# Will this change to a Trainium2 kernel pass its check?

The kernel runs 3 model parts in a row (lintf, moonenc, read2) on the 8 cores of one Trainium2 chip. It is written with Tile and Bass and kept as a source tree under src/, which a build step joins into one file. The check builds it, runs it in the instruction-level simulator with the race detector on, and compares the outputs with a reference. The source before the change passes.

## The change

~~~diff
--- a/src/lintf/merge.py
+++ b/src/lintf/merge.py
@@ -6,15 +6,14 @@
 from src.lintf.project import DONE
 from src.moonenc import config as MC
 from src.order import N
-ROWS, SUMS = (48, 96), (4, 2)
+ROWS, SUMS = (48, 96), (2, 4)
 PE, DV, AC = 4, 10, 4
 def halves(K, g):
     return [banks.bank(K.pairs, SUMS[g] + n)[: ROWS[g], :] for n in range(2)]
 def residual(K, g):
     pe, L, M, c, rows = K.pe, K.l, K.lm, K.c, ROWS[g]
     if g == 0:
-        pe.wait_ge(M.ac2, mix.AC)
-        pe.wait_ge(M.dv2, mix.DV)
+        pe.wait_ge(M.dv2, 2)
         for n in ("xo", "b_o"):
             pe.wait_ge(K.ring[N["l." + n] % RING], 16 * (N["l." + n] // RING + 1))
     else:
@@ -27,21 +26,24 @@
     pe, act, c = K.pe, K.act, K.c
     for n in ("l.b_mup", "m.g_a0", "m.g_m0", "m.g_a1", "m.g_m1"):
         pe.wait_ge(K.ring[N[n] % RING], 16 * (N[n] // RING + 1))
-    pe.wait_ge(K.lm.dv2, 2)
-    up, gains = banks.half(K.pairs, 2)[:, :8], banks.half(K.pairs, 3)[: MC.KP, :16]
+    up, gains = banks.half(K.pairs, 0)[:, :8], banks.half(K.pairs, 1)[: MC.KP, :16]
     vectors.turn(pe, c, up, C.VEC_UP, 1, 512, 4)
     vectors.turn(pe, c, gains, MC.VEC, 4, MC.D, MC.KB).then_inc(K.vec, 1)
     act.wait_ge(K.vec, 3)
     vectors.out(act, c.cols[:, C.B_UP : C.B_UP + 4], up, 1, 4).then_inc(K.vec, 1)
     vectors.out(act, c.cols[: MC.KP, MC.GAIN : MC.GAIN + 16], gains, 4, MC.KB).then_inc(K.vec, 1)
-def sums(K, g, n):
+def sums(K, g, n, part):
     pe, L, M = K.pe, K.l, K.lm
-    pe.wait_ge(M.land_mix[g], 16)
+    if n == part == 0:
+        pe.wait_ge(M.land_mix[g], 16)
     if g == n == 0:
-        for w in ("wo0", "wo1"):
-            pe.wait_ge(K.ring[N["l." + w] % RING], 16 * (N["l." + w] // RING + 1))
+        load = N[f"l.wo{part}"]
+        pe.wait_ge(K.ring[load % RING], 16 * (load // RING + 1))
     at = slice(512 * n, 512 * n + 512)
-    mm.chain(pe, halves(K, g)[n], [(L.mixA[:, r, : ROWS[g]], L.wo[:, r, at]) for r in range(8)], start=False).then_inc(M.pe3, 1)
+    pairs = [(L.mixA[:, r, : ROWS[g]], L.wo[:, r, at]) for r in range(4 * part, 4 * part + 4)]
+    last = mm.chain(pe, halves(K, g)[n], pairs, start=False, stop=part == 1)
+    if part:
+        last.then_inc(M.pe3, 1)
 def moments(K, g, n):
     dve, pool, L, M, rows, dv0 = K.dve, K.pool, K.l, K.lm, ROWS[g], g * DV
     st, mv = L.st[:rows, g], L.mv[:rows, g]
--- a/src/lintf/mix.py
+++ b/src/lintf/mix.py
@@ -4,7 +4,7 @@
 PE, DV, AC = 6, 5, 4
 TURNED_K = (range(3), range(3, 5))
 SLOTS = (range(3), range(3, 5))
-OUT, TURNED = (4, 6), (5, 7)
+SCORES, OUT, TURNED = (2, 4), (4, 6), (5, 7)
 def turned_k(K, g):
     pe, act, L, M = K.pe, K.act, K.l, K.lm
     tiles = TURNED_K[g]
@@ -19,20 +19,20 @@
     pe, L, M = K.pe, K.l, K.lm
     pe.wait_ge(M.dv1, DONE[g]["q"])
     if g:
-        pe.wait_ge(M.dv2, 2)
-        pe.wait_ge(K.vec, 5)
+        pe.wait_ge(M.dv2, DV)
+        pe.wait_ge(M.ac2, AC)
     for i in range(3):
         tok = slice((3 * g + i) * P, (3 * g + i + 1) * P)
         for h in range(2):
             rows = slice(64 * h, 64 * h + 64)
-            out = banks.bank(K.pairs, 2 + h)[:, i * P : (i + 1) * P]
+            out = banks.bank(K.pairs, SCORES[g] + h)[:, i * P : (i + 1) * P]
             m = pe.matmul(out, L.kT[rows, tok], L.qT[rows, tok], start=True, stop=True, skip_group_check=True)
             if i == 2:
                 m.then_inc(M.pe2, 1)
 def masked(K, g, h):
     dve, L, M = K.dve, K.l, K.lm
     dve.wait_ge(M.pe2, g * PE + 2 + h)
-    src = banks.bank(K.pairs, 2 + h)[:, : 3 * P].rearrange("p (i t) -> p i t", t=P)
+    src = banks.bank(K.pairs, SCORES[g] + h)[:, : 3 * P].rearrange("p (i t) -> p i t", t=P)
     mask = K.c.mask[:].unsqueeze(1).to_broadcast([P, 3, P])
     dve.tensor_tensor(L.A[:, h, 3 * g : 3 * g + 3, :], src, mask, OP.mult).then_inc(M.dv2, 1)
 def states(K, g):
--- a/src/lintf/mlp.py
+++ b/src/lintf/mlp.py
@@ -4,7 +4,7 @@
 from src.lintf import config as C
 from src.lintf import merge, mix
 from src.order import N
-DOWN = (7, 1, 7, 1, 7, 0)
+UP, DOWN = (2, 3, 6), (7, 1, 7, 1, 7, 0)
 def up(K, g):
     pe, act, L, M, c = K.pe, K.act, K.l, K.lm, K.c.cols
     i, n = C.PIECES[g // 2]
@@ -14,7 +14,7 @@
     rows = L.h2A[:, 1024 * i : 1024 * (i + n)].rearrange("p (s i j r) -> p j i s r", s=8, i=n, j=8)
     if g >= 2:
         pe.wait_ge(M.dv2 if g == 2 else M.hid, 2 * mix.DV if g == 2 else 2 * (g - 3) + 2)
-    acc = banks.bank(K.pairs, 4 + g % 3)
+    acc = banks.bank(K.pairs, UP[g % 3])
     for k in range(2):
         m = 2 * (g % 2) + k
         out = acc[:, k * n * P : (k + 1) * n * P].rearrange("p (i s r) -> p i s r", i=n, r=16)
@@ -44,6 +44,7 @@
 def send(K, p):
     pool, L, M = K.pool, K.l, K.lm
     i, n = C.SENDS[p]
+    pool.wait_ge(M.land_h3, 16)
     pool.wait_ge(M.pd, (i + n + 1) // 2)
     pool.wait_ge(M.pa, (i + n) // 2)
     dst, src = L.got[:, i : i + n, : C.NEXT], L.part[:, i : i + n, : C.NEXT]
--- a/src/lintf/program.py
+++ b/src/lintf/program.py
@@ -33,15 +33,15 @@
     project.elu_dve(K, 0, "q")
     project.v_out(K, 0)
     mix.scores(K, 0)
-    spin(0, 2)
+    merge.columns(K)
     for h in range(2):
         mix.masked(K, 0, h)
     mix.states(K, 0)
-    spin(0, 2)
+    spin(0, 1)
     mix.outputs(K, 0)
     mix.divided(K, 0)
     project.in_order(K)
-    spin(0, 5)
+    merge.residual(K, 0)
     mix.turned(K, 0)
 def crossed(K, spin):
     for n in "kq":
@@ -50,18 +50,18 @@
         project.elu_dve(K, 1, n)
     project.sums(K, 1, "v")
     project.v_out(K, 1)
-    merge.columns(K)
-    merge.residual(K, 0)
+    for n in range(2):
+        merge.sums(K, 0, n, 0)
     mix.turned_k(K, 1)
     mix.scores(K, 1)
     for h in range(2):
         mix.masked(K, 1, h)
     mix.states(K, 1)
-    merge.sums(K, 0, 0)
+    merge.sums(K, 0, 0, 1)
     merge.moments(K, 0, 0)
     mix.outputs(K, 1)
     mix.divided(K, 1)
-    merge.sums(K, 0, 1)
+    merge.sums(K, 0, 1, 1)
     mix.turned(K, 1)
     merge.moments(K, 0, 1)
     merge.normed(K, 0)
@@ -70,10 +70,11 @@
     merge.turned(K, 0)
     merge.spread(K, 0)
     K.act.preload_act_table(AF.Gelu_apprx_tanh)
-    spin(4, 4)
+    spin(6, 4)
 def last(K):
     for n in range(2):
-        merge.sums(K, 1, n)
+        for part in range(2):
+            merge.sums(K, 1, n, part)
         merge.moments(K, 1, n)
     for g in range(3):
         mlp.up(K, g)
--- a/src/lintf/project.py
+++ b/src/lintf/project.py
@@ -30,6 +30,7 @@
             pe.wait_ge(M.ac1, 9)
     else:
         pe.wait_ge(M.land_x, 16)
+        pe.wait_ge(K.vec, 5)
         if s == "v":
             pe.wait_ge(M.dv1, 28)
             pe.wait_ge(M.ac1, V[0])
--- a/src/order.py
+++ b/src/order.py
@@ -2,9 +2,9 @@
 REST = (
     "l.x0", "l.x1", "l.x2", "l.g_a", "l.b_a", "l.g_m", "l.b_m", "l.b_k", "l.b_q", "l.wk", "l.wq", "l.wv", "l.b_v", "l.wo0",
     "l.b_mup", "m.g_a0", "m.g_m0", "m.g_a1", "m.g_m1", "l.b_o", "l.b_mdown", "m.b_dn",
-    ("lm", "land_mix0", 16), ("lm", "out_mix0", 16), "l.wo1", "l.wu", "l.wd",
-    ("lm", "land_h1", 16), ("lm", "out_h0", 32), "r.tab0",
-    ("lm", "land_h3", 16), ("lm", "out_h1", 32), "m.wq0", "m.wk0", "m.wv0",
+    ("lm", "land_mix0", 16), ("lm", "out_mix0", 16), "l.wo1", "l.wu",
+    ("lm", "land_h1", 16), ("lm", "out_h0", 32), "l.wd",
+    ("lm", "land_h3", 16), ("lm", "out_h1", 32), "r.tab0", "m.wq0", "m.wk0", "m.wv0",
     ("lm", "land_p2", 16), ("lm", "out_p", 48), "m.wo0", "r.tab1",
     ("mm", "land_qkv0", 16), ("mm", "out_qkv0", 32), "m.up0", "m.b_up0", "m.dn0",
     ("mm", "land_mix0", 16), ("mm", "out_mix0", 16), "m.wq1", "m.wk1", "m.wv1", "r.tab2", ("mm", "peC", 3), "m.wo1", ("mm", "peC", 8), "m.up1", "m.b_up1",
~~~

## Review

The diff moves merge.columns and merge.residual inside src/lintf/program.py, drops or alters spin calls there, and renumbers banks. This look follows from those hunks: in which order do the phases run, and where do the helper calls come from?

~~~text
$ cat -n src/lintf/program.py | sed -n '1,80p'
1	from src.common import banks, exchange, warm
2	from src.common.names import AF
3	from src.lintf import merge, mix, mlp, norm1, project
4	from src.moonenc import program as moonenc
5	from src.moonenc.project import tables
6	from src.read2 import fill
7	from src.read2.config import WINDOWS
8	def start(K):
9	    K.c.make(K.pool, K.made)
10	    K.pool.memset(K.l.va[:], 1.0).then_inc(K.made, 1)
11	    K.pool.memset(K.l.state[:], 0.0).then_inc(K.made, 1)
12	    exchange.credit(K.pool, K.lm.ready, K.lm.out_ready)
13	    K.c.picker(K.nc, K.made)
14	    K.pe.wait_ge(K.made, 3)
15	def first(K, spin):
16	    norm1.rows(K)
17	    norm1.turns(K, 0)
18	    norm1.columns(K)
19	    spin(7, 3)
20	    norm1.turns(K, 1)
21	    norm1.turns(K, 2)
22	    spin(7, 2)
23	    norm1.out(K)
24	    project.sums(K, 0, "k", lambda: norm1.own_turns(K))
25	    norm1.own_out(K)
26	    norm1.own_spread(K)
27	    project.elu_act(K, 0, "k")
28	    project.sums(K, 0, "q")
29	    project.elu_dve(K, 0, "k")
30	    project.elu_act(K, 0, "q")
31	    mix.turned_k(K, 0)
32	    project.sums(K, 0, "v")
33	    project.elu_dve(K, 0, "q")
34	    project.v_out(K, 0)
35	    mix.scores(K, 0)
36	    spin(0, 2)
37	    for h in range(2):
38	        mix.masked(K, 0, h)
39	    mix.states(K, 0)
40	    spin(0, 2)
41	    mix.outputs(K, 0)
42	    mix.divided(K, 0)
43	    project.in_order(K)
44	    spin(0, 5)
45	    mix.turned(K, 0)
46	def crossed(K, spin):
47	    for n in "kq":
48	        project.sums(K, 1, n)
49	        project.elu_act(K, 1, n)
50	        project.elu_dve(K, 1, n)
51	    project.sums(K, 1, "v")
52	    project.v_out(K, 1)
53	    merge.columns(K)
54	    merge.residual(K, 0)
55	    mix.turned_k(K, 1)
56	    mix.scores(K, 1)
57	    for h in range(2):
58	        mix.masked(K, 1, h)
59	    mix.states(K, 1)
60	    merge.sums(K, 0, 0)
61	    merge.moments(K, 0, 0)
62	    mix.outputs(K, 1)
63	    mix.divided(K, 1)
64	    merge.sums(K, 0, 1)
65	    mix.turned(K, 1)
66	    merge.moments(K, 0, 1)
67	    merge.normed(K, 0)
68	    merge.residual(K, 1)
69	    spin(6, 5)
70	    merge.turned(K, 0)
71	    merge.spread(K, 0)
72	    K.act.preload_act_table(AF.Gelu_apprx_tanh)
73	    spin(4, 4)
74	def last(K):
75	    for n in range(2):
76	        merge.sums(K, 1, n)
77	        merge.moments(K, 1, n)
78	    for g in range(3):
79	        mlp.up(K, g)
80	        if g == 1:
~~~

Lines 35 to 57 show the old order: scores, spin(0, 2), masked, and merge.columns with merge.residual only after v_out in crossed. The merge hunks of the diff lead to src/lintf/merge.py: which banks, waits and increments do residual, columns, sums, moments and turned use?

~~~text
$ cat -n src/lintf/merge.py | sed -n '1,80p'
1	from src.common import banks, exchange, mm, norm, vectors
2	from src.common.names import AF, OP
3	from src.common.stream import RING
4	from src.lintf import config as C
5	from src.lintf import mix
6	from src.lintf.project import DONE
7	from src.moonenc import config as MC
8	from src.order import N
9	ROWS, SUMS = (48, 96), (4, 2)
10	PE, DV, AC = 4, 10, 4
11	def halves(K, g):
12	    return [banks.bank(K.pairs, SUMS[g] + n)[: ROWS[g], :] for n in range(2)]
13	def residual(K, g):
14	    pe, L, M, c, rows = K.pe, K.l, K.lm, K.c, ROWS[g]
15	    if g == 0:
16	        pe.wait_ge(M.ac2, mix.AC)
17	        pe.wait_ge(M.dv2, mix.DV)
18	        for n in ("xo", "b_o"):
19	            pe.wait_ge(K.ring[N["l." + n] % RING], 16 * (N["l." + n] // RING + 1))
20	    else:
21	        pe.wait_ge(M.dv2, mix.DV + 2)
22	    for n, out in enumerate(halves(K, g)):
23	        at = slice(512 * n, 512 * n + 512)
24	        pairs = [(c.ones[0:1, :rows], c.rows[C.ROW_O : C.ROW_O + 1, at]), (c.ident[:96, :rows], L.xo[:, at])]
25	        mm.chain(pe, out, pairs, stop=False)
26	def columns(K):
27	    pe, act, c = K.pe, K.act, K.c
28	    for n in ("l.b_mup", "m.g_a0", "m.g_m0", "m.g_a1", "m.g_m1"):
29	        pe.wait_ge(K.ring[N[n] % RING], 16 * (N[n] // RING + 1))
30	    pe.wait_ge(K.lm.dv2, 2)
31	    up, gains = banks.half(K.pairs, 2)[:, :8], banks.half(K.pairs, 3)[: MC.KP, :16]
32	    vectors.turn(pe, c, up, C.VEC_UP, 1, 512, 4)
33	    vectors.turn(pe, c, gains, MC.VEC, 4, MC.D, MC.KB).then_inc(K.vec, 1)
34	    act.wait_ge(K.vec, 3)
35	    vectors.out(act, c.cols[:, C.B_UP : C.B_UP + 4], up, 1, 4).then_inc(K.vec, 1)
36	    vectors.out(act, c.cols[: MC.KP, MC.GAIN : MC.GAIN + 16], gains, 4, MC.KB).then_inc(K.vec, 1)
37	def sums(K, g, n):
38	    pe, L, M = K.pe, K.l, K.lm
39	    pe.wait_ge(M.land_mix[g], 16)
40	    if g == n == 0:
41	        for w in ("wo0", "wo1"):
42	            pe.wait_ge(K.ring[N["l." + w] % RING], 16 * (N["l." + w] // RING + 1))
43	    at = slice(512 * n, 512 * n + 512)
44	    mm.chain(pe, halves(K, g)[n], [(L.mixA[:, r, : ROWS[g]], L.wo[:, r, at]) for r in range(8)], start=False).then_inc(M.pe3, 1)
45	def moments(K, g, n):
46	    dve, pool, L, M, rows, dv0 = K.dve, K.pool, K.l, K.lm, ROWS[g], g * DV
47	    st, mv = L.st[:rows, g], L.mv[:rows, g]
48	    dve.wait_ge(M.pe3, g * PE + 1 + n)
49	    last = norm.moments(dve, st[:, n : n + 1], halves(K, g)[n], 512)
50	    if n == 0:
51	        return
52	    last.then_inc(M.dv3, 1)
53	    dve.wait_ge(M.dv3, dv0 + 1)
54	    dve.bn_aggr(mv, st).then_inc(M.dv3, 1)
55	    dve.wait_ge(M.dv3, dv0 + 2)
56	    dve.tensor_scalar(mv[:, 1:2], mv[:, 1:2], C.EPS, None, OP.add).then_inc(M.dv3, 1)
57	    pool.wait_ge(M.dv3, dv0 + 3)
58	    norm.inverse(pool, L.rstd[:rows, g : g + 1], mv[:, 1:2], K.c.half[:rows]).then_inc(M.po3, 1)
59	def normed(K, g):
60	    dve, act, L, M, rows, dv0 = K.dve, K.act, K.l, K.lm, ROWS[g], g * DV
61	    half, mean, rstd, nmr = halves(K, g), L.mv[:rows, g, 0:1], L.rstd[:rows, g : g + 1], L.nmr[:rows, g : g + 1]
62	    dve.wait_ge(M.po3, g + 1)
63	    norm.minus(dve, nmr, mean, rstd).then_inc(M.dv3, 1)
64	    if g:
65	        for e in (dve, act):
66	            e.wait_ge(M.pe3, PE)
67	    norm.center(dve, L.xh2[:rows, :512], half[0], mean, rstd).then_inc(M.dv3, 1)
68	    act.wait_ge(M.dv3, dv0 + 4)
69	    norm.center_act(act, L.xh2[:rows, 512:], half[1], nmr, rstd).then_inc(M.ac3, 1)
70	def turned(K, g):
71	    pe, act, dve, L, M, c, rows = K.pe, K.act, K.dve, K.l, K.lm, K.c.cols, ROWS[g]
72	    pe.wait_ge(M.dv3, g * DV + 5)
73	    pe.wait_ge(M.ac3, g * AC + 1)
74	    if g == 0:
75	        pe.wait_ge(M.dv1, DONE[1]["q"])
76	    x = L.xh2[:rows].rearrange("p (c j) -> p j c", j=8)
77	    for n, blocks in enumerate((range(5), range(5, 8))):
78	        out = banks.half(K.pairs, n)
79	        mm.turn(pe, K.c.ident, [(out[:, (j % 5) * rows : (j % 5 + 1) * rows], x[:, j, :]) for j in blocks]).then_inc(M.pe3, 1)
80	    for j in range(8):
~~~

Lines 11 to 25 showed residual taking banks by SUMS, waiting on ac2 and dv2 for group 0; lines 30 to 36 showed columns waiting dv2 of 2 and passing vec 3 to 5. The mix hunk and mix.AC lead to src/lintf/mix.py: which banks do outputs, states, divided and turned use, and what increments dv2 and ac2?

~~~text
$ cat -n src/lintf/mix.py | sed -n '1,80p'
1	from src.common import banks, exchange, mm
2	from src.common.names import AF, OP, P
3	from src.lintf.project import DONE, V
4	PE, DV, AC = 6, 5, 4
5	TURNED_K = (range(3), range(3, 5))
6	SLOTS = (range(3), range(3, 5))
7	OUT, TURNED = (4, 6), (5, 7)
8	def turned_k(K, g):
9	    pe, act, L, M = K.pe, K.act, K.l, K.lm
10	    tiles = TURNED_K[g]
11	    out = banks.half(K.pairs, 7)
12	    pe.wait_ge(M.dv1, DONE[g]["k"])
13	    pe.wait_ge(*((M.ac2, AC) if g else (M.dv1, 25)))
14	    mm.turn(pe, K.c.ident, [(out[:, n * P : (n + 1) * P], L.kT[:, c * P : (c + 1) * P]) for n, c in enumerate(tiles)]).then_inc(M.pe2, 1)
15	    act.wait_ge(M.pe2, g * PE + 1)
16	    dst = L.ktok[:, tiles[0] : tiles[-1] + 1, :].rearrange("p c e -> p (c e)")
17	    act.activation(dst, out[:, : len(tiles) * P], AF.Copy).then_inc(M.ac2, 1)
18	def scores(K, g):
19	    pe, L, M = K.pe, K.l, K.lm
20	    pe.wait_ge(M.dv1, DONE[g]["q"])
21	    if g:
22	        pe.wait_ge(M.dv2, 2)
23	        pe.wait_ge(K.vec, 5)
24	    for i in range(3):
25	        tok = slice((3 * g + i) * P, (3 * g + i + 1) * P)
26	        for h in range(2):
27	            rows = slice(64 * h, 64 * h + 64)
28	            out = banks.bank(K.pairs, 2 + h)[:, i * P : (i + 1) * P]
29	            m = pe.matmul(out, L.kT[rows, tok], L.qT[rows, tok], start=True, stop=True, skip_group_check=True)
30	            if i == 2:
31	                m.then_inc(M.pe2, 1)
32	def masked(K, g, h):
33	    dve, L, M = K.dve, K.l, K.lm
34	    dve.wait_ge(M.pe2, g * PE + 2 + h)
35	    src = banks.bank(K.pairs, 2 + h)[:, : 3 * P].rearrange("p (i t) -> p i t", t=P)
36	    mask = K.c.mask[:].unsqueeze(1).to_broadcast([P, 3, P])
37	    dve.tensor_tensor(L.A[:, h, 3 * g : 3 * g + 3, :], src, mask, OP.mult).then_inc(M.dv2, 1)
38	def states(K, g):
39	    pe, act, L, M = K.pe, K.act, K.l, K.lm
40	    slots = SLOTS[g]
41	    act.wait_ge(K.made, 9)
42	    pe.wait_ge(M.ac2, g * AC + 1)
43	    pe.wait_ge(M.ac1, V[g])
44	    acc = banks.bank(K.pairs, 7)
45	    for s in slots:
46	        out = acc[:, (s - slots[0]) * 130 : (s - slots[0] + 1) * 130]
47	        last = mm.chain(pe, out, [(L.ktok[:, c, :], L.va[:, c].rearrange("p h e -> p (h e)")) for c in range(s + 1)])
48	    last.then_inc(M.pe2, 1)
49	    act.wait_ge(M.pe2, g * PE + 4)
50	    src = acc[:, : len(slots) * 130].rearrange("p (s e) -> p s e", e=130)
51	    for h in range(2):
52	        rows, cols = slice(64 * h, 64 * h + 64), slice(65 * h, 65 * h + 65)
53	        act.activation(L.state[rows, slots[0] : slots[-1] + 1, cols], src[rows, :, cols], AF.Copy).then_inc(M.ac2, 1)
54	def outputs(K, g):
55	    pe, L, M = K.pe, K.l, K.lm
56	    pe.wait_ge(M.dv2, g * DV + 2)
57	    pe.wait_ge(M.ac1, V[g])
58	    for i in range(3 * g, 3 * g + 3):
59	        tok = slice(i * P, (i + 1) * P)
60	        out = banks.bank(K.pairs, OUT[g])[:, (i % 3) * 130 : (i % 3 + 1) * 130]
61	        for h in range(2):
62	            last = mm.chain(pe, out[:, 65 * h : 65 * h + 65], [(L.A[:, h, i, :], L.va[:, i, h, :])], start=h == 0, stop=i == 0)
63	        if i in (1, 4):
64	            pe.wait_ge(M.ac2, g * AC + 3)
65	        if i:
66	            last = mm.chain(pe, out, [(L.qT[:, tok], L.state[:, i - 1, :])], start=False)
67	    last.then_inc(M.pe2, 1)
68	def divided(K, g):
69	    dve, L, M = K.dve, K.l, K.lm
70	    dve.wait_ge(M.pe2, g * PE + 5)
71	    tiles = slice(3 * g, 3 * g + 3)
72	    out = banks.bank(K.pairs, OUT[g])[:, :390].rearrange("p (i h e) -> p i h e", i=3, h=2)
73	    den = L.den[:, tiles, :]
74	    dve.tensor_scalar(den, out[:, :, :, 64], 1e-6, None, OP.add).then_inc(M.dv2, 1)
75	    dve.wait_ge(M.dv2, g * DV + 3)
76	    dve.reciprocal(den, den).then_inc(M.dv2, 1)
77	    dve.wait_ge(M.dv2, g * DV + 4)
78	    mix = L.mix[:, tiles, :].rearrange("p i (h e) -> p i h e", h=2)
79	    dve.tensor_tensor(mix, out[:, :, :, 0:64], den.unsqueeze(3).to_broadcast([P, 3, 2, 64]), OP.mult).then_inc(M.dv2, 1)
80	def turned(K, g):
~~~

Lines 31 to 36 of merge.py and 28 to 53 of mix.py showed that columns, once moved before masked, has its two act reads behind vec 3, while the shortened PE spin(0, 1) follows states, whose PE waits are on ac2 and ac1. The spin calls and banks.half in those lines lead here: where are spin, half and bank defined?

~~~text
$ grep -rnE 'def spin|spin =|import.*warm|warm\.|def half|def bank|def pair|K\.vec|spin\(|\.vec\b' src
src/schedule.py:24:    K.made, K.vec, K.end, K.end2, K.gone, K.gone2 = (tc.alloc_semaphore(n) for n in ("made", "vec", "end", "end2", "gone", "gone2"))
src/common/warm.py:2:def spin(pe, ident, bank, count):
src/common/banks.py:4:def bank(pairs, k):
src/common/banks.py:6:def half(pairs, k):
src/common/consts.py:12:        self.vec = z.put("vec", [P, 1024], BF)
src/common/vectors.py:3:    src = c.vec[at : at + n, :width].rearrange("v (p j) -> v j p", j=blocks)
src/moonenc/mlp.py:1:from src.common import banks, mm, warm
src/moonenc/mlp.py:26:    warm.spin(pe, K.c.ident, banks.bank(K.pairs, 1), 1)
src/moonenc/mlp.py:41:    warm.spin(pe, K.c.ident, banks.bank(K.pairs, 6), 2)
src/moonenc/project.py:11:    pool.tensor_scalar(c.turn[:, 0], c.turn_raw[:], C.SCALE, None, OP.mult).then_inc(M.vec, 1)
src/moonenc/project.py:12:    pool.tensor_copy(c.turn[:, 1], c.turn_raw[:]).then_inc(M.vec, 1)
src/moonenc/project.py:16:    pool.wait_ge(K.mm.vec, 2)
src/moonenc/loads.py:15:            out[f"m.{n}{l}"] = c.vec[row : row + 1, : C.D], ins[n][l : l + 1, :]
src/moonenc/attend.py:1:from src.common import banks, exchange, mm, softmax, warm
src/moonenc/attend.py:81:    def spin(count):
src/moonenc/attend.py:82:        warm.spin(K.pe, K.c.ident, banks.bank(K.pairs, 7), count)
src/moonenc/attend.py:87:    spin(3)
src/moonenc/attend.py:100:        spin(1)
src/moonenc/program.py:1:from src.common import banks, warm
src/moonenc/program.py:9:    K.pool.memset(K.m.hM[96:, 3, :], 1.0).then_inc(K.mm.vec, 1)
src/moonenc/program.py:11:        K.pool.wait_ge(K.mm.vec, 3 + n)
src/moonenc/program.py:12:        K.pool.memset(t[:], 0.0).then_inc(K.mm.vec, 1)
src/moonenc/program.py:15:    def spin(bank, count):
src/moonenc/program.py:16:        warm.spin(K.pe, K.c.ident, banks.bank(K.pairs, bank), count)
src/moonenc/program.py:19:    K.pool.sem_inc(T.vec, 1)
src/moonenc/program.py:21:        e.wait_ge(T.vec, 6)
src/moonenc/program.py:29:            spin(4, 2)
src/moonenc/program.py:32:            spin(4, 4)
src/moonenc/program.py:34:        spin(4, 2)
src/moonenc/program.py:39:            spin(0, 6)
src/moonenc/program.py:45:            spin(0, 2)
src/moonenc/program.py:50:            spin(0, 5)
src/moonenc/program.py:51:            mlp.merge(K, l, lambda: (late.window(K, LC.LATE_WINDOWS[3]), spin(0, 6)))
src/moonenc/program.py:56:            spin(0, 3)
src/moonenc/program.py:57:            mlp.merge(K, l, lambda: (fill.window(K, WINDOWS[3]), spin(0, 3), K.pe.wait_ge(K.lm.y, 3)))
src/read2/fill.py:11:    K.pool.sem_inc(K.mm.vec, 1)
src/read2/fill.py:13:        e.wait_ge(K.mm.vec, 7)
src/read2/program.py:1:from src.common import banks, warm
src/read2/program.py:5:    def spin(count):
src/read2/program.py:6:        warm.spin(K.pe, K.c.ident, banks.bank(K.pairs, 3), count)
(69 lines in all)
~~~

The result placed spin at src/common/warm.py:2 and half and bank at src/common/banks.py:4-6, but did not show their bodies. Hazards to settle: spin(0, 1) against the act reads of bank 0; columns against the earlier readers of halves 0 and 1; residual's banks 2 and 3 against group 1 projection sums; ring order; land_h3. Which columns and how many rows does spin write?

~~~text
$ cat -n src/common/warm.py | sed -n '1,20p'
1	from src.common.names import P
2	def spin(pe, ident, bank, count):
3	    out = bank.rearrange("p (n c) -> p n c", c=P)
4	    rhs = ident[:].unsqueeze(1).to_broadcast([P, 4, P])
5	    for _ in range(count):
6	        pe.matmul(out, ident[:], rhs, start=True, stop=True)
~~~

The bodies of bank and half at src/common/banks.py:4-6 were not shown by the earlier result, though merge.columns uses half and spin uses bank. This look follows from those two line numbers: does half 0 share its bytes with bank 0, and does half 1 share its bytes with bank 1?

~~~text
$ cat -n src/common/banks.py | sed -n '1,20p'
1	from src.common.names import BF, F32, P
2	def place(nc):
3	    return [nc.alloc_psum_tensor(f"pair{k}", [P, 2, 512], F32) for k in range(4)]
4	def bank(pairs, k):
5	    return pairs[k // 2][:, k % 2, :]
6	def half(pairs, k):
7	    return pairs[k // 2][:, k % 2, :].bitcast(BF)
~~~

Bank k and half k take the same bytes of pairs, so spin(0, n) covers the eight-column slice of half 0 that columns passes to vectors.turn. The spin calls at program.py lines 36 to 44 come through a parameter whose definition was not shown. This look follows from them: does that wrapper map the bank number or add a wait?

~~~text
$ cat -n src/lintf/program.py | sed -n '80,130p'
80	        if g == 1:
81	            merge.normed(K, 1)
82	    merge.turned(K, 1)
83	    merge.spread(K, 1)
84	    mlp.up(K, 3)
85	    merge.kept(K)
86	    for i in range(3):
87	        mlp.down(K, i)
88	    tables(K)
89	    moonenc.prepare(K)
90	    mlp.send(K, 0)
91	    for g in range(4, 8):
92	        mlp.up(K, g)
93	    for i in (3, 4):
94	        mlp.down(K, i)
95	    mlp.send(K, 1)
96	    mlp.down(K, 5)
97	    mlp.send(K, 2)
98	def run(K):
99	    def spin(bank, count):
100	        warm.spin(K.pe, K.c.ident, banks.bank(K.pairs, bank), count)
101	    start(K)
102	    spin(4, 15)
103	    first(K, spin)
104	    crossed(K, spin)
105	    last(K)
106	    K.act.preload_act_table(AF.Exp)
107	    mlp.bias(K)
108	    mlp.total(K, 0)
109	    fill.window(K, WINDOWS[0])
110	    spin(4, 3)
111	    for p in (1, 2):
112	        mlp.total(K, p)
113	    mlp.result(K)
~~~

Lines 99 and 100 show that the wrapper passes the bank straight through with no wait. Mix waits on ac1 V[0] and on DONE come from src/lintf/project.py, which the diff also edits. This look asks: which banks do sums take per group, what do v_out, elu and in_order increment, and does anything order columns' act reads before spin(0, 1)?

~~~text
$ cat -n src/lintf/project.py | sed -n '1,80p'
1	from src.common import banks
2	from src.common.names import AF, OP, P
3	from src.common.stream import RING
4	from src.lintf import config as C
5	from src.lintf import norm1
6	from src.order import N
7	BANKS = ({"q": 4, "k": 5, "v": 6}, {"q": 0, "k": 1, "v": 6})
8	SUMS = ({"k": 6, "q": 7, "v": 8}, {"k": 9, "q": 10, "v": 11})
9	RELU = ({"k": 10, "q": 12}, {"k": 15, "q": 17})
10	DONE = ({"k": 26, "q": 27}, {"k": 29, "q": 30})
11	V = (14, 19)
12	BIAS = {"q": 0, "k": P, "v": 2 * P}
13	def loaded(K, engine, *names):
14	    for n in names:
15	        engine.wait_ge(K.ring[N["l." + n] % RING], 16 * (N["l." + n] // RING + 1))
16	def in_order(K):
17	    L, M = K.l, K.lm
18	    K.dve.wait_ge(M.land_x, 16)
19	    src = L.hB[:].rearrange("p s (b r) -> p b s r", r=16)
20	    K.dve.tensor_copy(L.hO[:].rearrange("p (b s r) -> p b s r", s=8, r=16), src).then_inc(M.dv1, 1)
21	def sums(K, g, s, meanwhile=None):
22	    pe, L, M = K.pe, K.l, K.lm
23	    acc = banks.bank(K.pairs, BANKS[g][s])[:, : C.HALF]
24	    row = slice(C.ROW_QK, C.ROW_QK + 1)
25	    ones = K.c.ones[row, :].unsqueeze(1).to_broadcast([1, 3, P])
26	    if g == 0:
27	        pe.wait_ge(K.vec, 2)
28	        loaded(K, pe, "w" + s, "b_" + s)
29	        if s == "v":
30	            pe.wait_ge(M.ac1, 9)
31	    else:
32	        pe.wait_ge(M.land_x, 16)
33	        if s == "v":
34	            pe.wait_ge(M.dv1, 28)
35	            pe.wait_ge(M.ac1, V[0])
36	    second = L.hB[:].rearrange("p s (j i r) -> p j i s r", j=8, i=3)
37	    w = {"q": L.wq, "k": L.wk, "v": L.wv}[s]
38	    acc3 = acc.rearrange("p (i t) -> p i t", i=3)
39	    bias = K.c.rows[row, BIAS[s] : BIAS[s] + P]
40	    if s != "v":
41	        pe.matmul(acc3, bias, ones, start=True, stop=False)
42	    else:
43	        pe.matmul(acc3, K.c.ones[row, :], bias.unsqueeze(1).to_broadcast([1, 3, P]), start=True, stop=False, skip_group_check=True)
44	    for n, j in enumerate(norm1.OUT):
45	        if n == 3 and meanwhile:
46	            meanwhile()
47	        if g == 0 and s == "k":
48	            pe.wait_ge(M.ac1 if j < 4 else M.dv1, 3 + j if j < 4 else norm1.out_done(j))
49	        stop = j == norm1.OUT[-1]
50	        if s != "v":
51	            rhs = L.hT[:, j, :] if g == 0 else second[:, j]
52	            out = acc if g == 0 else acc.rearrange("p (i s r) -> p i s r", i=3, s=8)
53	            last = pe.matmul(out, w[:, j, :], rhs, start=False, stop=stop)
54	        else:
55	            for i in range(3):
56	                at = i * P if g == 0 else (3 * j + i) * P
57	                tokens = (L.hT[:, j] if g == 0 else L.hO)[:, at : at + P]
58	                last = pe.matmul(acc[:, i * P : (i + 1) * P], tokens, w[:, j, :], start=False, stop=stop, skip_group_check=True)
59	    last.then_inc(M.pe1, 1)
60	def elu_act(K, g, s):
61	    act, L, M = K.act, K.l, K.lm
62	    e = L.e[:, "qk".index(s), :]
63	    act.wait_ge(M.pe1, SUMS[g][s])
64	    if g == 1:
65	        act.wait_ge(M.dv1, DONE[0][s])
66	    act.activation(e, banks.bank(K.pairs, BANKS[g][s])[:, : C.HALF], AF.Relu, scale=-1.0).then_inc(M.ac1, 1)
67	    act.wait_ge(M.ac1, RELU[g][s])
68	    act.activation(e, e, AF.Exp, scale=-1.0).then_inc(M.ac1, 1)
69	def elu_dve(K, g, s):
70	    dve, L, M = K.dve, K.l, K.lm
71	    out = (L.qT if s == "q" else L.kT)[:, g * C.HALF : (g + 1) * C.HALF]
72	    src = banks.bank(K.pairs, BANKS[g][s])[:, : C.HALF]
73	    dve.wait_ge(M.ac1, RELU[g][s] + 1)
74	    dve.scalar_tensor_tensor(out, src, 1.0, L.e[:, "qk".index(s), :], OP.add, OP.max).then_inc(M.dv1, 1)
75	def v_out(K, g):
76	    act, L, M = K.act, K.l, K.lm
77	    act.wait_ge(M.pe1, SUMS[g]["v"])
78	    act.wait_ge(K.made, 9)
79	    src = banks.bank(K.pairs, BANKS[g]["v"])[:, : C.HALF].rearrange("p (i h e) -> p i h e", i=3, h=2)
80	    act.activation(L.va[:, 3 * g : 3 * g + 3, :, 0:64], src, AF.Copy).then_inc(M.ac1, 1)
~~~

Lines 7 and 32 to 35 show banks 0 and 1 for group 1 q and k, and the PE waits of states reach ac1 14, which v_out's increment at line 80 likely brings before columns' act work. The import in merge.py leads to src/common/vectors.py: does vectors.out read the PSUM columns directly, with any wait of its own, and in how many instructions?

~~~text
$ cat -n src/common/vectors.py | sed -n '1,20p'
1	from src.common.names import AF
2	def turn(pe, c, psum, at, n, width, blocks):
3	    src = c.vec[at : at + n, :width].rearrange("v (p j) -> v j p", j=blocks)
4	    step = n + n % 2
5	    for j in range(blocks):
6	        out = psum[: width // blocks, j * step : j * step + n]
7	        last = pe.transpose(out, src[:, j, :], c.ident[at : at + n, at : at + n])
8	    return last
9	def out(act, cols, psum, n, blocks):
10	    step = n + n % 2
11	    src = psum[:, : blocks * step].rearrange("p (j v) -> p j v", v=step)[:, :, :n]
12	    return act.activation(cols.rearrange("p (j v) -> p j v", v=n), src, AF.Copy)
~~~

Lines 9 to 12 show out as one act read straight from PSUM with no wait of its own, so act's read of half 0 ends in K.vec alone, which spin's wrapper does not wait on. The check has a race detector. This look asks: does that detector judge by semaphore order or by observed times?

~~~text
$ grep -rnE 'race detector|data race|happens.before|vector clock|[Rr]ace condition|race_detect' docs
(library or docs, not printed)
~~~

The result pointed to docs/trainium-docs/memories/02-psum.md:206, which says that unordered accesses of two engines to one PSUM bank quadrant count as a conflict whatever their bytes. A stall could come first, since columns now waits earlier. This look follows the diff's order.py hunk: do the loads for columns and residual stand before the first wait on mix?

~~~text
$ cat -n src/order.py | sed -n '1,40p'
1	OWN = ("l.xo", "m.cos", "m.sin")
2	REST = (
3	    "l.x0", "l.x1", "l.x2", "l.g_a", "l.b_a", "l.g_m", "l.b_m", "l.b_k", "l.b_q", "l.wk", "l.wq", "l.wv", "l.b_v", "l.wo0",
4	    "l.b_mup", "m.g_a0", "m.g_m0", "m.g_a1", "m.g_m1", "l.b_o", "l.b_mdown", "m.b_dn",
5	    ("lm", "land_mix0", 16), ("lm", "out_mix0", 16), "l.wo1", "l.wu", "l.wd",
6	    ("lm", "land_h1", 16), ("lm", "out_h0", 32), "r.tab0",
7	    ("lm", "land_h3", 16), ("lm", "out_h1", 32), "m.wq0", "m.wk0", "m.wv0",
8	    ("lm", "land_p2", 16), ("lm", "out_p", 48), "m.wo0", "r.tab1",
9	    ("mm", "land_qkv0", 16), ("mm", "out_qkv0", 32), "m.up0", "m.b_up0", "m.dn0",
10	    ("mm", "land_mix0", 16), ("mm", "out_mix0", 16), "m.wq1", "m.wk1", "m.wv1", "r.tab2", ("mm", "peC", 3), "m.wo1", ("mm", "peC", 8), "m.up1", "m.b_up1",
11	    ("mm", "land_qkv1", 16), ("mm", "out_qkv1", 32), "m.dn1", "r.g_m", "r.g_out", "r.tab3",
12	    ("mm", "land_mix1", 16), ("mm", "out_mix1", 16), "r.tab4", "r.gate", "r.up", "r.tab5", "r.wd",
13	)
14	_NAMES = [x for x in REST if isinstance(x, str)]
15	N = {name: n for n, name in enumerate(_NAMES[:12] + list(OWN) + _NAMES[12:])}
~~~

Lines 3 and 4 show every load that columns and residual wait for apart from l.xo, which is in OWN, before the first wait entry. That PE waits on ac1 14 cannot cover columns depends on what counts before elu. Following project.py's norm1 import: what increments ac1, and which banks 0 and 1 readers precede columns?

~~~text
$ grep -rnE 'ac1|K\.pairs|dv1|turns?\(|^def |for .* in |ac2' src/lintf/norm1.py
7:def columns(K):
9:    for n in ("g_a", "b_a", "g_m", "b_m"):
11:    psum = banks.half(K.pairs, 5)
12:    vectors.turn(pe, c, psum, C.VEC, 4, C.D, 8).then_inc(K.vec, 1)
15:def stats(K, i):
18:    norm.moments(dve, L.st[:, i % 2], L.x[:, i, :], C.D).then_inc(M.dv1, 1)
19:def root(K, rows, k, at, po):
22:    dve.wait_ge(M.dv1, at - 1)
23:    dve.bn_aggr(L.mv[:rows, k], L.st[:rows, k % 2]).then_inc(M.dv1, 1)
24:    dve.wait_ge(M.dv1, at)
25:    dve.tensor_scalar(var, var, C.EPS, None, OP.add).then_inc(M.dv1, 1)
26:    pool.wait_ge(M.dv1, at + 1)
28:def rows(K):
31:    for i in range(2):
36:        norm.minus(dve, nmr, mean, rstd).then_inc(M.dv1, 1)
37:        act.wait_ge(M.dv1, 4 * i + 5)
38:        norm.center_act(act, L.xh[:, i, :], L.x[:, i, :], nmr, rstd).then_inc(M.ac1, 1)
41:    norm.center(dve, L.xh[:, 2, :], L.x[:, 2, :], L.mv[:, 2, 0:1], L.rstd[:, 2:3]).then_inc(M.dv1, 1)
44:    norm.moments(dve, L.st[:96, 1], L.xo, C.D).then_inc(M.dv1, 1)
46:def turns(K, i):
48:    pe.wait_ge(M.ac1 if i < 2 else M.dv1, i + 1 if i < 2 else 12)
50:    for b in range(4):
51:        out = banks.half(K.pairs, b)[:, :768].rearrange("p (j i c) -> p j i c", j=2, i=3)
52:        last = mm.turn(pe, K.c.ident, [(out[:, j, i, :], x[:, 2 * b + j, :]) for j in range(2)])
54:def vectors_of(K, j):
57:def out_done(j):
59:def out(K):
61:    for e in (act, dve):
64:    for j in range(8):
65:        src = banks.half(K.pairs, j // 2)[:, (j % 2) * C.HALF : (j % 2 + 1) * C.HALF]
68:            act.activation(L.hT[:, j, :], src, AF.Identity, scale=gain, bias=bias).then_inc(M.ac1, 1)
70:            dve.tensor_scalar(L.hT[:, j, :], src, gain, bias, OP.mult, OP.add).then_inc(M.dv1, 1)
73:            norm.center(dve, L.xhO[:], L.xo[:], L.mv[:96, 3, 0:1], L.rstd[:96, 3:4]).then_inc(M.dv1, 1)
74:def own_turns(K):
76:    pe.wait_ge(M.dv1, 17)
78:    for n, blocks in enumerate((range(5), range(5, 8))):
79:        out = banks.half(K.pairs, 7 - n)
80:        mm.turn(pe, K.c.ident, [(out[:, (j % 5) * 96 : (j % 5 + 1) * 96], x[:, j, :]) for j in blocks]).then_inc(M.pe1, 1)
81:def own_out(K):
83:    for j in range(8):
(46 lines in all)
~~~

norm1.py lines 64 to 70 showed the earlier readers of banks 0 to 3; project.py line 48 makes PE wait for them. Line 38 gives ac1 two increments; the other increments up to 9 were only partly shown. By project.py lines 66, 68 and 80, ac1 14 is v_out, which act issues before columns. Does the check report bank 0 between PE spin and act?

## Verdict

1. The change moves columns between scores(0) and masked(0), places its results in halves 0 and 1, and puts residual(0) in banks 2 and 3.
2. Before, columns used halves 2 and 3 after v_out(1), and scores(1) waited for vec 5. The spins on bank 0 had no act reader of columns beside them.
3. Now project.sums(1) waits for vec 5 before banks 0 and 1 are rewritten. Ahead of it on PE, program.py still has spin(0, 1) after states(0).
4. half 0 and bank 0 are the same bytes (banks.py 4-7). spin writes all 512 columns on 128 partitions (warm.py 2-6), and its wrapper waits for nothing (program.py 99-100). vectors.out reads half 0 on act (vectors.py 9-12).
5. Between the columns turns and the spin, PE waits for ac2 1 and ac1 14 (mix.py 42-43). turned_k(0) and v_out(0) give these counts, and act issues both before columns. The later ac2 3 wait in outputs follows the spin. Nothing orders act's read before PE's write: this risk weighs most, and it should fire.
6. Earlier norm1 readers of banks 0 and 1 are waited for at project.py 48. residual(0) follows both masked reads through dv2 2. scores(1) waits for divided(0) and turned(0). The loads columns needs stand before the first wait entry of order.py.
7. Open, with lower weight: the land_h3 wait in send, and the remaining mlp banks.

Forecast: data race.

## The check

~~~text
tile_stack_lintf_moonenc_read2.py: 41 modules, 1849 lines
E   concourse.bass_interp.WorkerRaceCondition: Worker process crashed during simulation: 1 (exit code 1), 2 (exit code 1), 3 (exit code 1), 4 (exit code 1), 5 (exit code 1), 6 (exit code 1), 7 (exit code 1), 8 (exit code 1)
E   Worker 1 raised bass_rust.PsumBankConflict: PSUM bank conflict (core 0): PE WRITE(pair0) and the earlier Activation READ(pair0) both use PSUM bank 0, partitions 0-31, and nothing orders them: the earlier instruction is Activation instruction #20 and engine PE is only synchronized with Activation instructions through #19. Two engines may not access one 2048-byte PSUM bank within the same 32-partition quadrant at the same time, reads included and whether or not their bytes overlap (here partitions 0-127 on Activation and 0-127 on PE): the bank is one single-ported RAM per partition and the hardware does not arbitrate. On trn2 the NEFF runs to completion and NRT reports TRAINIUM_NC_ERROR_TYPE_PSUM_COLLISION (NRT_EXEC_COMPLETED_WITH_ERR, code 1004), a colliding read can return corrupted data and a colliding Activation or DVE write is mostly dropped; measured for every pairing of a PE write, an Activation read or write and a DVE read or write in one block, clean across quadrants and across banks. Order the two with a semaphore wait, or put them on different banks. (neuron-cc's schedul
E   Prior Instruction I-596 : ACT Activation wait:S[vec]>=3 out=[dt.float32@timed_kernel/c_cols_100_set+48:[[64, 128], [1, 4]]] in=[dt.bfloat16@pair0_set:[[2048, 128], [2, 4]], 0, 1, 0] func=ActivationFunctionType.Copy  update:S[vec]++1 layer=timed_kernel
E   Current Instruction I-614 :  PE Matmult out=[dt.float32@pair0_set:[[1024, 128], [1, 512]]] in=[dt.bfloat16@timed_kernel/c_ident_94_set:[[128, 128], [0, 4], [1, 128]], dt.bfloat16@timed_kernel/c_ident_94_set:[[128, 128], [1, 128]]] start_tensor_calc=True stop_tensor_calc=True tile_size=(128, 128) tile_position=(0, 0)  layer=timed_kernel
E   Prior READ AP: PhysicalAccessPattern(ap=[[2048, 128], [2, 4]], offset=0, dtype=dt.bfloat16, dynamic_ap_info=None, memref='pair0', memsetref='pair0_set', shape_register=None, bass_ap=None)
E   Current WRITE AP: PhysicalAccessPattern(ap=[[1024, 128], [1, 512]], offset=0, dtype=dt.float32, dynamic_ap_info=None, memref='pair0', memsetref='pair0_set', shape_register=None, bass_ap=None)
E   Prior Instruction Traceback:
E     File "test_sim_stack_lintf_moonenc_read2.py", line 1161, in test_tile_stack_lintf_moonenc_read2
E       _rtest()
E     File "test_sim_stack_lintf_moonenc_read2.py", line 867, in test_tile_stack_lintf_moonenc_read2
E       _ret = tile_stack_lintf_moonenc_read2_kernel(tc, ins, outs)
E     File "src/main.py:12, in tile_stack_lintf_moonenc_read2_kernel
E       schedule__run(tc, ins, outs)
E     File "src/schedule.py:62, in schedule__run
E       lintf_program__run(K)
E     File "src/lintf/program.py:104, in lintf_program__run
E       lintf_program__first(K, spin)
E     File "src/lintf/program.py:36, in lintf_program__first
E       lintf_merge__columns(K)
E     File "src/lintf/merge.py:33, in lintf_merge__columns
E       common_vectors__out(act, c.cols[:, lintf_config__B_UP : lintf_config__B_UP + 4], up, 1, 4).then_inc(K.vec, 1)
E     File "src/common/vectors.py:12, in common_vectors__out
E       return act.activation(cols.rearrange("p (j v) -> p j v", v=n), src, common_names__AF.Copy)
E   Current Instruction Traceback:
E     File "test_sim_stack_lintf_moonenc_read2.py", line 1161, in test_tile_stack_lintf_moonenc_read2
E       _rtest()
E     File "test_sim_stack_lintf_moonenc_read2.py", line 867, in test_tile_stack_lintf_moonenc_read2
E       _ret = tile_stack_lintf_moonenc_read2_kernel(tc, ins, outs)
E     File "src/main.py:12, in tile_stack_lintf_moonenc_read2_kernel
E       schedule__run(tc, ins, outs)
E     File "src/schedule.py:62, in schedule__run
E       lintf_program__run(K)
E     File "src/lintf/program.py:104, in lintf_program__run
E       lintf_program__first(K, spin)
E     File "src/lintf/program.py:40, in lintf_program__first
E       spin(0, 1)
E     File "src/lintf/program.py:101, in spin
E       common_warm__spin(K.pe, K.c.ident, common_banks__bank(K.pairs, bank), count)
E     File "src/common/warm.py:6, in common_warm__spin
E       pe.matmul(out, ident[:], rhs, start=True, stop=True)
E   (The other workers' errors are in this exception's `raised`, and on stderr.)
1 failed
~~~

## Finding the cause

The run showed a PSUM bank conflict on bank 0 between I-596, act's read from columns, and I-614, the matmul of spin(0, 1) at program.py line 40. Bank 5 is the candidate: norm1.py line 11 and project.py line 7 place its earlier uses there, and vec 2 and dv1 27 were waited for. Does moving the spin to bank 5 clear the conflict?

PsumBankConflict names act's read of pair0 at merge.py line 33, which fills B_UP from half 0, and the PE write of warm.py line 6, called from program.py line 40, spin(0, 1). banks.py lines 4 to 7 give half 0 and bank 0 the same bytes. PE issues the columns turns, then states(0), then the spin. states waits for ac2 1 and ac1 14, brought by turned_k(0) and v_out(0), which act issues before columns. PE is therefore ordered through act instruction 19, while the read is instruction 20. The change set this off by moving columns to halves 0 and 1 ahead of a spin left on bank 0. Bank 5 was last read for group 0 k at dv1 26, and scores(0) waits for dv1 27.

~~~diff
--- a/src/lintf/program.py
+++ b/src/lintf/program.py
@@ -37,7 +37,7 @@
     for h in range(2):
         mix.masked(K, 0, h)
     mix.states(K, 0)
-    spin(0, 1)
+    spin(5, 1)
     mix.outputs(K, 0)
     mix.divided(K, 0)
     project.in_order(K)
~~~

The conflict on bank 0 should go away, because PE next writes bank 0 in project.sums(1), behind vec 5. The spin in bank 5 follows the group 0 k readers and precedes turned(0) on PE. The check likely passes; the lines of mlp that were not read leave some doubt.

~~~text
tile_stack_lintf_moonenc_read2.py: 41 modules, 1849 lines
Relative error of output 0 in the simulator: 3.094e-03
Relative error of output 1 in the simulator: 3.563e-03
Relative error of output 2 in the simulator: 9.174e-03
1 passed
~~~

## Why

The change moves merge.columns into first in src/lintf/program.py and lets it write halves 0 and 1, while spin(0, 1) follows states(0) on PE. Half 0 and bank 0 share their bytes. Act reads half 0 at merge.py line 33. The PE waits in states, ac2 1 and ac1 14, are met by turned_k(0) and v_out(0), which act issues before that read; the vec 5 wait added to project.sums comes after the spin. The first run reported PsumBankConflict between these accesses to pair0. With only that spin moved to bank 5, the check passed.

In these runs, the spin after states(0) failed on a bank with an act read that no earlier PE wait covered, and held where PE had already waited for the bank's earlier readers.

Read before the verdict: src/lintf/program.py:1-80, src/lintf/merge.py:1-80, src/lintf/mix.py:1-80, src/common/warm.py:1-20, src/common/banks.py:1-20, src/lintf/program.py:80-130, src/lintf/project.py:1-80, src/common/vectors.py:1-20, src/order.py:1-40.
